# Will this change to a Trainium2 kernel pass its check?

The kernel runs 3 model parts in a row (bertl, mixerl, mpt1b) on the 8 cores of one Trainium2 chip. It is written with Tile and Bass and kept as a source tree under src/, which a build step joins into one file. The check builds it, runs it in the instruction-level simulator with the race detector on, and compares the outputs with a reference. The source before the change passes.

## The change

~~~diff
--- a/src/bertl/ffn.py
+++ b/src/bertl/ffn.py
@@ -29,7 +29,7 @@
             yield from up_part(k, n, h, k["hid_first"], a)
             if (n, h) == (1, 0):
                 put_off_down(k)
-                k.stream.catch_up(9, k.last_gelu)
+                k.stream.catch_up(13, k.last_gelu)
         if n == 2:
             yield Done("first_up")
         for t in range(a, z):
@@ -38,7 +38,7 @@
                 yield send(k, "first", *sends[t])
     yield Done("first_done")
 def lane_rest(k):
-    yield Need("b_first2")
+    yield Need("delta_sent")
     for n in REST:
         yield Need(f"x1_{n}")
         k[f"x1_in{n}"].land()
--- a/src/bertl/norm_m.py
+++ b/src/bertl/norm_m.py
@@ -16,6 +16,8 @@
     total = OwnerSum(k, 96, 7)
     yield total.add_flipped(k["x1c"])
     for n, (a, z) in enumerate(((0, 3), (3, 5), (5, 6))):
+        if n == 1:
+            yield Need("rest_turned")
         yield Need(f"b_first{n}")
         k[f"rs_first{n}"].land()
         for t in range(a, z):
--- a/src/bertl/oproj.py
+++ b/src/bertl/oproj.py
@@ -86,10 +86,11 @@
     yield r.turn()
     yield Need("first_done")
     yield from r.project()
-    k.stream.catch_up(4, k.last_stats)
+    k.stream.catch_up(8, k.last_stats)
     yield r.normalize()
     yield Done("rest_projected")
     yield r.turn_back()
+    yield Done("rest_turned")
     yield from r.share_all()
 def publish(k, n, width):
     x1T, every = k[f"x1T{n}"], k.keep(f"x1_all{n}", k.buf(f"x1_all{n}"))
--- a/src/common/flip.py
+++ b/src/common/flip.py
@@ -3,7 +3,7 @@
 BF16 = mybir.dt.bfloat16
 def flip_tiles(k, every, out):
     for i, copy in enumerate((k.nc.vector.tensor_copy, k.nc.scalar.copy)):
-        copy(out=out[:, :, i * 128 : (i + 1) * 128], in_=flip(k, every[:, i, :], 128))
+        k.last_turned = copy(out=out[:, :, i * 128 : (i + 1) * 128], in_=flip(k, every[:, i, :], 128))
         yield Step(pe=0.55, v=0.75 * (i == 0), s=1.05 * (i == 1), slack=0.7)
 def flip(k, src, rows, blocks=8, strided=False, bank=None):
     ps = (bank or k.banks.misc)((128, blocks, rows), BF16)
--- a/src/common/warm.py
+++ b/src/common/warm.py
@@ -6,11 +6,11 @@
     def __init__(self, k):
         self.k, self.z = k, k.buf("zeros")
         k.nc.vector.memset(self.z, 0.0)
-    def emit(self, n, bank=None):
+    def emit(self, n, bank=None, rhs=None):
         if n:
-            ps = bank() if bank else self.k.banks.single()
+            ps, rhs = bank() if bank else self.k.banks.single(), self.z if rhs is None else rhs
             for _ in range(n):
-                self.k.nc.tensor.matmul(ps, lhsT=self.z[:, :128], rhs=self.z, start=True, stop=True)
+                self.k.nc.tensor.matmul(ps, lhsT=self.z[: rhs.shape[0], :128], rhs=rhs, start=True, stop=True)
     def step(self, n, bank=None):
         self.emit(n, bank)
         return Step(pe=mm(n, 512))
--- a/src/mixerl/channel_ffn.py
+++ b/src/mixerl/channel_ffn.py
@@ -4,21 +4,16 @@
 from src.common.flip import flip
 from src.common.reduce import OwnerSum
 from src.common.weave import Done, Need, Step
-from src.mixerl import channel_norm
 from src.mixerl.config import CRIT, HIDDEN_TILES, K_STEPS, ROWS
 TILES = {"crit": (0, 2), "rest": (2, 6)}
 def crit(k):
     hid, part, turned = (k.keep(f"{b}_crit", k.buf(f"{b}_crit")) for b in ("hid2", "part2", "h2T"))
     yield from turn(k, 0, turned)
-    k.keep("crit_begun", k.last_turned)
-    yield Done("crit_begun")
     for i in range(2):
         for h in range(HIDDEN_TILES):
             rhs, out = lambda j: turned[:, i, j, :], hid[:, h, i : i + 1, :]
             yield from up_unit(k, k["w_cup"], h, 128, rhs, K_STEPS, out, "p (i t) -> p i t", dict(i=1), k["b_fold"])
         if i == 0:
-            channel_norm.send_rest(k, k.last_gelu)
-            yield Done("h2_rest", 2.6, 5.7)
             yield from turn(k, 1, turned)
         yield from down(k, "crit", i, "vs", 8)
         yield send(k, "crit", i, i + 1, 2.3)
@@ -26,7 +21,7 @@
 def turn(k, i, turned):
     yield Need(f"h2_crit{i}")
     k[f"h2_crit{i}_in"].land()
-    k.last_turned = k.nc.vector.tensor_copy(out=turned[:, i, :, :], in_=flip(k, k[f"h2_crit{i}"][:, 0, :], 128))
+    k.nc.vector.tensor_copy(out=turned[:, i, :, :], in_=flip(k, k[f"h2_crit{i}"][:, 0, :], 128))
     yield Step(pe=0.55, v=0.75)
 def rest(k):
     yield Need("h2_rest")
--- a/src/mixerl/channel_norm.py
+++ b/src/mixerl/channel_norm.py
@@ -21,10 +21,9 @@
     ps, mine = flip(k, n, ROWS), k.keep("h2T_rest", k.buf("h2T_rest"))
     nc.vector.tensor_copy(out=mine, in_=ps[:, :, CRIT:])
     yield Step(pe=0.5, v=0.6)
-def send_rest(k, after):
     every = k.keep("h2_rest", k.buf("h2_rest"))
-    arrival = to_all(k, every.rearrange("p r j t -> p r (j t)"), k["h2T_rest"].rearrange("p j t -> p (j t)"), after=after)
-    k.keep("h2_rest_in", arrival)
+    k.keep("h2_rest_in", to_all(k, every.rearrange("p r j t -> p r (j t)"), mine.rearrange("p j t -> p (j t)")))
+    yield Done("h2_rest", 3.0, 5.7)
 def residual(k):
     yield Need("h2_crit1")
     yield Idle("v")
--- a/src/mixerl/token_mix.py
+++ b/src/mixerl/token_mix.py
@@ -13,12 +13,9 @@
     for a in range(0, HIDDEN_TILES, half):
         ps = k.banks.misc((128, half, 128))
         for j in range(a, a + half):
-            last = chain(k, ps[:, j - a, :], [(w_tu[:, r, j * 128 : (j + 1) * 128], hx[:, r, :]) for r in range(CORES)])
-            if j == 0:
-                k.keep("tok_begun", last)
+            chain(k, ps[:, j - a, :], [(w_tu[:, r, j * 128 : (j + 1) * 128], hx[:, r, :]) for r in range(CORES)])
         for j in range(a, a + half):
             nc.scalar.activation(out=uT[:, j, :], in_=ps[:, j - a, :], func=ACT.Gelu_apprx_tanh, bias=k["b_tu"][:, j : j + 1], scale=1.0)
-    k.stream.catch_up(8, k["tok_begun"])
     acc, delta = [k.banks.single((128, n, 128)) for n in (4, 2)], k.buf("delta")
     for i in range(6):
         base, step = TILES[i]
--- a/src/mixerl/token_norm.py
+++ b/src/mixerl/token_norm.py
@@ -8,6 +8,7 @@
     norm.affine(k, h, y0, mean, rstd, k["row_gt"][:ROWS, :], k["row_bt"][:ROWS, :], tmp)
     yield Step(v=4.2)
     k.keep("hx_in", to_owners(k, k.keep("hx", k.buf("hx")), h, "R p (S c) -> S p R c", c=128))
+    k.warmer.emit(9, rhs=h[:, :512])
     yield Done("hx_sent")
     yield Done("hx", 1.8, 1.4)
 
--- a/src/mpt1b/mlp.py
+++ b/src/mpt1b/mlp.py
@@ -11,6 +11,7 @@
     yield Need("n3")
     k["n3_in"].land()
     yield from flip_tiles(k, k["n3_all"], k.keep("n3T", k.buf("n3T")))
+    k.keep("n3_turned", k.last_turned)
     yield Done("n3T")
 def lane(k):
     yield Need("n3T")
--- a/src/mpt1b/plan.py
+++ b/src/mpt1b/plan.py
@@ -2,7 +2,7 @@
 from src.mpt1b.config import CHUNKS, ROWS
 BUFFERS = {
     **{f"w_pup{n}": Buf((128, 4, 1024), "load", "end" if n < 2 else "norm") for n in range(4)},
-    **{f"w_pdown{n}": Buf((128, 2, 2048), "ffn" if n < 1 else "ffn5", "end") for n in range(4)},
+    **{f"w_pdown{n}": Buf((128, 2, 2048), "ffn" if n < 2 else "ffn5", "end") for n in range(4)},
     "n3": Buf((ROWS, 1024), "mffn", "mffn"),
     "n3T": Buf((128, 8, 256), "mffn", "p.down"),
     "n3_all": Buf((128, 2, 1024), "chan", "p.up"),
--- a/src/schedule.py
+++ b/src/schedule.py
@@ -27,10 +27,9 @@
     yield Need("x2_begun")
     sent = [first(0, 1, 2, k["x2_begun"])]
     yield Done("y0_out", 0, 2.9)
-    yield Need("crit_begun")
-    sent += [first(1, 0, 2, k["crit_begun"]), first(2, 512, 1, k["crit_begun"])]
+    yield Need("n3T")
+    sent += [first(1, 0, 2, k["n3_turned"]), first(2, 512, 1, k["n3_turned"])]
     yield Done("y0_out", 0, 5.8)
-    yield Need("n3T")
     for x in sent:
         x.store()
     yield Need("y0_rest")
~~~

## Review

The change touches streams, norm order, a warm-up matmul that reads h, buffer lifetimes and Done/Need names. Which orders does src/schedule.py give the lanes, and where do the x2_begun, n3T and crit_begun names stand there?

~~~text
$ cat -n src/schedule.py | sed -n '1,62p'
1	from concourse import mybir
2	from src.bertl import attention, ffn as bffn, loads as bloads, norm_m, oproj, qkv
3	from src.common.outputs import Outgoing
4	from src.common.warm import Warmer
5	from src.common.weave import Alone, Done, Idle, Need, Weaver
6	from src.mixerl import channel_ffn, channel_norm, fold, loads as mloads, token_mix, token_norm
7	from src.mpt1b import fold as pfold, loads as ploads, mlp, norm as pnorm
8	ENGINES = {mybir.EngineType.PE, mybir.EngineType.Activation, mybir.EngineType.DVE, mybir.EngineType.SP}
9	def spine(k):
10	    yield from norm_m.first(k)
11	    yield from token_norm.lane(k)
12	    yield from token_mix.lane(k)
13	    yield from channel_norm.lane(k)
14	def tail(k):
15	    yield from channel_ffn.finish(k, "crit")
16	    yield from pnorm.lane(k)
17	def side_work(k):
18	    yield Need("columns_b")
19	    yield Need("mix1_sent")
20	    yield Idle("v")
21	    yield mloads.prepare(k)
22	    yield Idle("v")
23	    yield fold.fold(k)
24	def outputs(k):
25	    y0, y1 = k.outs[0], k.outs[1]
26	    first = lambda n, row, step, after: Outgoing(k, k.buf(f"y0_all_first{n}"), k["y0_first"][32 * n : 32 * n + 32, :], y0, ((2, row, step),), after)
27	    yield Need("x2_begun")
28	    sent = [first(0, 1, 2, k["x2_begun"])]
29	    yield Done("y0_out", 0, 2.9)
30	    yield Need("crit_begun")
31	    sent += [first(1, 0, 2, k["crit_begun"]), first(2, 512, 1, k["crit_begun"])]
32	    yield Done("y0_out", 0, 5.8)
33	    yield Need("n3T")
34	    for x in sent:
35	        x.store()
36	    yield Need("y0_rest")
37	    sent = [Outgoing(k, k.buf("y0_all_rest"), k["y0_rest"], y0, ((4, 768, 1),))]
38	    sent.append(Outgoing(k, k.buf("y1_all_crit"), k["y1_crit"], y1, ((2, 1, 2),)))
39	    yield Done("y0_rest_out", 0, 8.5)
40	    yield Need("y1_rest")
41	    last = Outgoing(k, k.buf("y1_all_rest"), k["y1_rest"][32:, :], y1, ((2, 0, 2), (2, 512, 1)))
42	    yield Done("y1_out", 3.0, 5.7)
43	    for x in sent:
44	        x.store()
45	    yield Need("p1")
46	    last.store()
47	def run(k):
48	    with k.tc.manual_schedule(engines=ENGINES):
49	        bloads.load_early(k)
50	        k.warmer = Warmer(k)
51	        qkv.make_room(k)
52	        k.warmer.emit(11)
53	        bloads.load_late(k)
54	        mloads.load_up(k)
55	        ploads.load_up(k)
56	        bloads.load_rows_late(k)
57	        mloads.load_rest(k)
58	        Weaver(k.warmer).run([
59	            spine(k), tail(k), norm_m.rest(k), channel_ffn.finish(k, "rest"), outputs(k), mlp.finish(k),
60	            Alone(attention.lane(k)), channel_ffn.crit(k), channel_norm.residual(k), mlp.turn(k), side_work(k), pfold.lane(k),
61	            oproj.rest(k), bffn.lane_first(k), bffn.lane_rest(k), channel_ffn.rest(k), mlp.lane(k),
62	        ])
~~~

src/schedule.py gives outputs(k) a Need on n3T at line 33. What do catch_up's count and instruction do in src/common/stream.py?

~~~text
$ cat -n src/common/stream.py | sed -n '1,45p'
1	from itertools import groupby
2	from src.common.order import wait_for
3	class Load:
4	    def __init__(self, out, in_, tile=None):
5	        self.out, self.in_, self.tile = out, in_, out if tile is None else tile
6	def issue(k, loads, engine=None):
7	    for x in loads:
8	        (engine or k.nc.sync).dma_start(out=x.out, in_=x.in_)
9	class Stream:
10	    EARLY, LATE = 6, 3
11	    def __init__(self, k):
12	        self.k, self.queue, self.n, self.used = k, [], 0, self.EARLY
13	        self.ring = [k.tc.alloc_semaphore(f"stream{x}") for x in range(self.EARLY)]
14	    def add(self, loads, after=None):
15	        for tile, group in groupby(loads, key=lambda x: id(x.tile)):
16	            self.section(list(group), after)
17	    def section(self, loads, after):
18	        k, tile, turns = self.k, loads[0].tile, {}
19	        done = {}
20	        with k.tc.tile_critical(name=f"load{self.n}", done=done) as section:
21	            for x in loads:
22	                landed = self.ring[self.n % self.used]
23	                self.n += 1
24	                if landed in turns:
25	                    k.nc.sync.wait_ge(landed, 16 * turns[landed])
26	                turns[landed] = turns.get(landed, 0) + 1
27	                k.nc.sync.dma_start(out=x.out, in_=x.in_).then_inc(landed, 16)
28	            done.update({(sem, 16 * n): [tile] for sem, n in turns.items()})
29	        if after is not None:
30	            wait_for(k, section, after, "the links have room then")
31	    def put_off(self, loads):
32	        self.queue += loads
33	    def catch_up(self, n, after):
34	        self.used = self.LATE
35	        self.add(self.queue[:n], after)
36	        del self.queue[:n]
37	def by_partition(k, name, weight):
38	    t = k.keep(name, k.buf(name))
39	    return [Load(t, weight.rearrange("(p j) n -> p j n", p=128))]
40	def by_rows(k, name, weight, parts=1, slot=0):
41	    t = k.keep(name, k.buf(name, slot))
42	    view = weight.rearrange("(j p) n -> p j n", p=128)
43	    n = view.shape[1]
44	    step = n // parts
45	    return [Load(t[:, a : a + step, :], view[:, a : a + step, :], t) for a in range(0, n, step)]
~~~

catch_up takes the first n queued Load entries, groups them by tile, and gates the section on an instruction through wait_for; only 3 of the ring semaphores are used after that. Where in src/ are loads put off, issued and caught up?

~~~text
$ grep -rnE 'put_off|catch_up|stream\.|last_gelu|last_stats|last_turned|tok_begun|crit_begun|n3_turned|put_off_down|Stream\(|by_rows|by_partition|issue\(' src
src/mpt1b/loads.py:10:    k.stream.add(pieces(k, "w_pup", "mpt1b_w_up"))
src/mpt1b/loads.py:11:def put_off_down(k):
src/mpt1b/loads.py:12:    k.stream.put_off(pieces(k, "w_pdown", "mpt1b_w_down"))
src/bertl/norm_m.py:10:        k.stream.catch_up(4, k.last_stats)
src/bertl/inputs.py:13:    issue(k, [Load(k["x1"][:, a:z, :], view[:, a:z, :]) for a, z in ((0, 2), (2, 5))])
src/bertl/attention.py:104:    k.stream.catch_up(14, r.turned)
src/bertl/ffn.py:6:from src.mpt1b.loads import put_off_down
src/bertl/ffn.py:31:                put_off_down(k)
src/bertl/ffn.py:32:                k.stream.catch_up(9, k.last_gelu)
src/bertl/loads.py:5:from src.common.stream import Load, by_partition, by_rows, issue
src/bertl/loads.py:10:    wq, wk, wv = (by_partition(k, f"w_{n}", w[f"bertl_w_{n}"]) for n in "qkv")
src/bertl/loads.py:11:    issue(k, x[:4] + wq + wk + x[4:] + wv)
src/bertl/loads.py:19:    issue(k, by_rows(k, "w_o", w["bertl_w_o"], 2))
src/bertl/loads.py:20:    issue(k, by_rows(k, "w_up", w["bertl_w_up"]) + by_rows(k, "w_down", w["bertl_w_down"]))
src/bertl/loads.py:26:        issue(k, own + [Load(t[n : n + 1, :], k.ins["bertl_b_o"][:].partition_broadcast(1))], k.nc.gpsimd)
src/bertl/loads.py:29:    k.stream.put_off(rows(k, {"row_gm": w["bertl_g_m"], "row_bm": w["bertl_b_m"]}))
src/bertl/oproj.py:89:    k.stream.catch_up(4, k.last_stats)
src/schedule.py:30:    yield Need("crit_begun")
src/schedule.py:31:    sent += [first(1, 0, 2, k["crit_begun"]), first(2, 512, 1, k["crit_begun"])]
src/common/norm.py:11:        self.k.last_stats = self.k.nc.vector.bn_stats(out=self.st[: self.rows, self.n, :], in_=x)
src/common/stream.py:6:def issue(k, loads, engine=None):
src/common/stream.py:31:    def put_off(self, loads):
src/common/stream.py:33:    def catch_up(self, n, after):
src/common/stream.py:37:def by_partition(k, name, weight):
src/common/stream.py:40:def by_rows(k, name, weight, parts=1, slot=0):
src/common/columns.py:12:        issue(k, loads, engine)
src/common/ffn.py:12:    k.last_gelu = k.nc.scalar.activation(out=out, in_=src, func=ACT.Gelu_apprx_tanh, bias=0.0 if bias is None else bias[:, h : h + 1], scale=1.0)
src/common/program.py:16:        self.consts, self.stream = Consts(self), Stream(self)
src/mixerl/channel_ffn.py:13:    k.keep("crit_begun", k.last_turned)
src/mixerl/channel_ffn.py:14:    yield Done("crit_begun")
src/mixerl/channel_ffn.py:20:            channel_norm.send_rest(k, k.last_gelu)
src/mixerl/channel_ffn.py:29:    k.last_turned = k.nc.vector.tensor_copy(out=turned[:, i, :, :], in_=flip(k, k[f"h2_crit{i}"][:, 0, :], 128))
src/mixerl/loads.py:3:from src.common.stream import Load, by_rows
src/mixerl/loads.py:8:    k.stream.add([Load(raw[:, :256], vec[:512].rearrange("(r q) -> r q", r=2), raw), Load(raw[:, 256:], vec[512:].rearrange("(r q) -> r q", r=2), raw)])
src/mixerl/loads.py:9:    k.stream.add(by_rows(k, "w_cup", k.ins["mixerl_w_c0up"], 4))
src/mixerl/loads.py:14:    k.stream.put_off([Load(tu[i * OWN : (i + 1) * OWN, :, :], tile_rows(view, i).rearrange("(r q) d -> q r d", q=OWN), tu) for i in range(6)])
src/mixerl/loads.py:15:    k.stream.put_off(by_rows(k, "w_td", w["mixerl_w_td0"], 4))
src/mixerl/loads.py:16:    k.stream.put_off(rows(k, {"row_gt": w["mixerl_g_t0"], "row_bt": w["mixerl_b_t0"], "row_bcd": w["mixerl_b_c0down"]}))
src/mixerl/loads.py:17:    k.stream.put_off(by_rows(k, "w_cdown", w["mixerl_w_c0down"], 4))
src/mixerl/token_mix.py:18:                k.keep("tok_begun", last)
(41 lines in all)
~~~

The grep over src/ listed catch_up at attention.py 104, norm_m.py 10, ffn.py 32 and oproj.py 89, the one in token_mix.py missing from the 40 printed of 41. How many Load entries does src/mixerl/loads.py queue?

~~~text
$ cat -n src/mixerl/loads.py | sed -n '1,24p'
1	from concourse import mybir
2	from src.common.rows import rows
3	from src.common.stream import Load, by_rows
4	from src.common.tokens import OWN, tile_rows
5	from src.common.weave import Step
6	def load_up(k):
7	    raw, vec = k.keep("td_raw", k.buf("td_raw")), k.ins["mixerl_b_td0"]
8	    k.stream.add([Load(raw[:, :256], vec[:512].rearrange("(r q) -> r q", r=2), raw), Load(raw[:, 256:], vec[512:].rearrange("(r q) -> r q", r=2), raw)])
9	    k.stream.add(by_rows(k, "w_cup", k.ins["mixerl_w_c0up"], 4))
10	def load_rest(k):
11	    w = k.ins
12	    tu = k.keep("w_tu", k.buf("w_tu"))
13	    view = w["mixerl_w_tu0"]
14	    k.stream.put_off([Load(tu[i * OWN : (i + 1) * OWN, :, :], tile_rows(view, i).rearrange("(r q) d -> q r d", q=OWN), tu) for i in range(6)])
15	    k.stream.put_off(by_rows(k, "w_td", w["mixerl_w_td0"], 4))
16	    k.stream.put_off(rows(k, {"row_gt": w["mixerl_g_t0"], "row_bt": w["mixerl_b_t0"], "row_bcd": w["mixerl_b_c0down"]}))
17	    k.stream.put_off(by_rows(k, "w_cdown", w["mixerl_w_c0down"], 4))
18	def prepare(k):
19	    nc, raw = k.nc, k["td_raw"]
20	    ps = k.banks.misc((128, 6), mybir.dt.bfloat16)
21	    for at, cols in ((0, slice(1, 256, 2)), (2, slice(0, 255, 2)), (4, slice(256, 384))):
22	        nc.tensor.transpose(ps[:, at : at + 2], raw[:, cols], k.consts.eye[:2, :2])
23	    nc.vector.tensor_copy(out=k.keep("b_td", k.buf("b_td")), in_=ps)
24	    return Step(pe=0.3, v=0.2)
~~~

How many pieces per weight does src/mpt1b/loads.py queue for w_pdown, and in which order?

~~~text
$ cat -n src/mpt1b/loads.py | sed -n '1,18p'
1	from src.common.stream import Load
2	def pieces(k, name, weight):
3	    view = k.ins[weight].rearrange("(j p) n -> p j n", p=128)
4	    steps, n, loads = view.shape[1] // 4, view.shape[2], []
5	    for x in range(4):
6	        t = k.keep(f"{name}{x}", k.buf(f"{name}{x}"))
7	        loads += [Load(t[:, j, a : a + 1024], view[:, x * steps + j, a : a + 1024], t) for j in range(steps) for a in range(0, n, 1024)]
8	    return loads
9	def load_up(k):
10	    k.stream.add(pieces(k, "w_pup", "mpt1b_w_up"))
11	def put_off_down(k):
12	    k.stream.put_off(pieces(k, "w_pdown", "mpt1b_w_down"))
13	class Parts:
14	    def __init__(self, k, name, n, steps):
15	        self.parts, self.each = [k[f"{name}{x}"] for x in range(n)], steps // n
16	    def __getitem__(self, at):
17	        p, j, cols = at
18	        return self.parts[j // self.each][p, j % self.each, cols]
~~~

pieces() gives w_pdown four loads per tile if the weight has 2048 columns, likely 16; load_rest queues 6, 4, rows of 3 names, then 4. What condition guards catch_up(4) at line 10 of src/bertl/norm_m.py, and what follows b_first in the changed loop?

~~~text
$ cat -n src/bertl/norm_m.py | sed -n '1,35p'
1	from src.bertl.config import EPS
2	from src.common import norm
3	from src.common.reduce import OwnerSum
4	from src.common.weave import Done, Idle, Need, Step
5	def finish(k, which, total, rows):
6	    n2, y0 = k.buf(f"n2_{which}"), k.keep(f"y0_{which}", k.buf(f"y0_{which}"))
7	    v = total.value()
8	    mean, rstd = norm.stats(k, v, rows, EPS)
9	    if which == "rest":
10	        k.stream.catch_up(4, k.last_stats)
11	    norm.affine(k, y0, v, mean, rstd, k["row_gm"][:rows, :], k["row_bm"][:rows, :], n2[:rows, :])
12	    return Step(v=4.2)
13	def first(k):
14	    yield Need("x1c2")
15	    yield Need("rest_projected")
16	    total = OwnerSum(k, 96, 7)
17	    yield total.add_flipped(k["x1c"])
18	    for n, (a, z) in enumerate(((0, 3), (3, 5), (5, 6))):
19	        yield Need(f"b_first{n}")
20	        k[f"rs_first{n}"].land()
21	        for t in range(a, z):
22	            yield total.add_tile(t, k[f"rcv_first{n}"][:, t - a, :])
23	    yield finish(k, "first", total, 96)
24	def rest(k):
25	    yield Need("m_crit_sent")
26	    yield Need("b_rest0")
27	    k["rs_rest0"].land()
28	    rcv, total = k["rcv_rest0"], OwnerSum(k, 64, 5)
29	    yield total.add_flipped(k["x1r"])
30	    for t in range(4):
31	        yield total.add_tile(t, rcv[:, t, :])
32	    yield Need("n3_sent")
33	    yield Idle("v")
34	    yield finish(k, "rest", total, 64)
35	    yield Done("y0_rest")
~~~

In src/bertl/ffn.py, which events does each lane wait for, and who gives b_first?

~~~text
$ cat -n src/bertl/ffn.py | sed -n '1,54p'
1	from src.bertl.config import FIRST, HIDDEN_TILES, K_STEPS, PARTS, REST, WIDTHS
2	from src.common.exchange import to_owners
3	from src.common.ffn import down_unit, up_unit
4	from src.common.tokens import OWN
5	from src.common.weave import Done, Need
6	from src.mpt1b.loads import put_off_down
7	def up_part(k, n, h, hid, at, each=8):
8	    x, w = k[f"x1_all{n}"], WIDTHS[n] // OWN
9	    out = hid[:, h, at : at + w, :].rearrange("p i (r q) -> p r i q", q=OWN)
10	    rhs = lambda j: x[:, :, j, :]
11	    return up_unit(k, k["w_up"], h, w * 128, rhs, K_STEPS, out, "p (r i q) -> p r i q", dict(r=8, q=OWN), k["b_up"], each)
12	def down(k, which, t, who, each=8):
13	    hid, part = k[f"hid_{which}"], k[f"part_{which}"]
14	    return down_unit(k, k["w_down"], lambda j: hid[:, j, t, :], HIDDEN_TILES, 0, part[:, t, :], who, each)
15	def send(k, which, n, a, z, after=None):
16	    rcv = k.keep(f"rcv_{which}{n}", k.buf(f"rcv_{which}{n}"))
17	    k.keep(f"rs_{which}{n}", to_owners(k, rcv, k[f"part_{which}"][:, a:z, :], "R (S q) i c -> S (R q) i c", after, q=OWN))
18	    return Done(f"b_{which}{n}", 2.6 if which == "first" else 5.0, 1.45 * (z - a))
19	def lane_first(k):
20	    sends = {2: (0, 0, 3), 4: (1, 3, 5), 5: (2, 5, 6)}
21	    for n in FIRST:
22	        _, a, z = PARTS[n]
23	        yield Need(f"x1_{n}")
24	        k[f"x1_in{n}"].land()
25	        if n == 0:
26	            for b in ("hid", "part"):
27	                k.keep(f"{b}_first", k.buf(f"{b}_first"))
28	        for h in range(HIDDEN_TILES):
29	            yield from up_part(k, n, h, k["hid_first"], a)
30	            if (n, h) == (1, 0):
31	                put_off_down(k)
32	                k.stream.catch_up(9, k.last_gelu)
33	        if n == 2:
34	            yield Done("first_up")
35	        for t in range(a, z):
36	            yield from down(k, "first", t, "vs")
37	            if t in sends:
38	                yield send(k, "first", *sends[t])
39	    yield Done("first_done")
40	def lane_rest(k):
41	    yield Need("b_first2")
42	    for n in REST:
43	        yield Need(f"x1_{n}")
44	        k[f"x1_in{n}"].land()
45	        if n == REST[0]:
46	            for b in ("hid", "part"):
47	                k.keep(f"{b}_rest", k.buf(f"{b}_rest"))
48	        for h in range(HIDDEN_TILES):
49	            yield from up_part(k, n, h, k["hid_rest"], PARTS[n][1], 4)
50	    for t in range(4):
51	        yield from down(k, "rest", t, "ss", 4)
52	    yield Need("m_crit_landed")
53	    yield send(k, "rest", 0, 0, 4, k["m_crit_landed"])
54	    yield Done("b_rest_sent")
~~~

In src/bertl/oproj.py, which instructions does share_all hold?

~~~text
$ cat -n src/bertl/oproj.py | sed -n '1,80p'
1	from concourse import mybir
2	from src.bertl.config import EPS, FIRST, K_STEPS, OWNED, PARTS, REST, WIDTHS
3	from src.common import norm
4	from src.common.exchange import to_all
5	from src.common.flip import flip
6	from src.common.mm import chain_steps
7	from src.common.tokens import OWN
8	from src.common.weave import Done, Need, Step, mm
9	ALU, IDENTITY = mybir.AluOpType, mybir.ActivationFunctionType.Identity
10	def column(c, tokens):
11	    return c.unsqueeze(2).broadcast_to([128, K_STEPS, tokens])
12	class Rows:
13	    def __init__(self, k, g):
14	        self.k, self.g, self.rows = k, g, OWNED[g]
15	    def turn(self):
16	        k, g, rows = self.k, self.g, self.rows
17	        k[f"mix{g}_in"].land()
18	        self.mixT = k.buf(f"mixT{g}")
19	        ps = flip(k, k[f"mixR{g}"].rearrange("p r f -> p (r f)"), rows)
20	        self.turned = k.nc.vector.tensor_tensor(out=self.mixT, in0=ps, in1=column(k["b_v"], rows), op=ALU.add)
21	        return Step(pe=0.5, v=0.15 + rows * 0.0084)
22	    def steps(self):
23	        k, g = self.k, self.g
24	        return [(k.consts.eye_ones[g], k[f"x_own{g}"])] + [(self.mixT[:, j, :], k["w_o"][:, j, :]) for j in range(K_STEPS)]
25	    def half(self, h):
26	        k, cols = self.k, slice(h * 512, (h + 1) * 512)
27	        if h == 0:
28	            self.halves, self.stats = [k.banks.single()[: self.rows, :] for _ in range(2)], norm.Stats(k, self.rows)
29	        yield from chain_steps(k, self.halves[h], [(lhs, rhs[:, cols]) for lhs, rhs in self.steps()], 512, 3)
30	        self.stats.add(self.halves[h])
31	        yield Step(v=0.7, slack=0.7)
32	    def normalize(self):
33	        k = self.k
34	        mean, rstd = self.stats.finish(EPS)
35	        self.n1 = k.buf(f"n1_{self.g}")
36	        for h, acc in enumerate(self.halves):
37	            norm.normalize(k, self.n1[:, h * 512 : (h + 1) * 512], acc, mean, rstd)
38	        return Step(v=2.7)
39	    def turn_back(self):
40	        self.normed = flip(self.k, self.n1, self.rows)
41	        return Step(pe=0.4)
42	    def share(self, n):
43	        k, (_, a, z), width = self.k, PARTS[n], WIDTHS[n]
44	        x1T, tmp = k.keep(f"x1T{n}", k.buf(f"x1T{n}")), k.buf(f"x1_tmp{n}")
45	        k.nc.vector.tensor_tensor(out=tmp, in0=self.normed[:, :, a * OWN : z * OWN], in1=column(k["g_a"], width), op=ALU.mult)
46	        k.nc.vector.tensor_tensor(out=x1T, in0=tmp, in1=column(k["b_a"], width), op=ALU.add)
47	        yield Step(pe=0.2, v=1.0)
48	        yield from publish(k, n, width)
49	class HalfRows(Rows):
50	    def project(self):
51	        k, n = self.k, self.rows
52	        self.acc, self.stats = k.banks.single(), norm.Stats(k, 2 * n)
53	        for j, (lhs, rhs) in enumerate(self.steps()):
54	            for h in range(2):
55	                out = self.acc[h * n : (h + 1) * n, :]
56	                k.nc.tensor.matmul(out, lhsT=lhs, rhs=rhs[:, h * 512 : (h + 1) * 512], start=j == 0, stop=j == K_STEPS)
57	            if j % 3 == 2:
58	                yield Step(pe=mm(3, 512))
59	        self.stats.add(self.acc)
60	        yield Step(v=0.7, slack=0.7)
61	    def normalize(self):
62	        k, n, s = self.k, self.rows, self.stats
63	        k.nc.vector.tensor_copy(out=s.st[:n, 1, :], in_=s.st[n : 2 * n, 0, :])
64	        s.rows, s.n = n, 2
65	        s.finish(EPS)
66	        k.nc.vector.tensor_copy(out=s.mv[n : 2 * n, :], in_=s.mv[:n, :])
67	        self.n1 = k.buf(f"n1_{self.g}")
68	        norm.normalize(k, self.n1, self.acc, s.mv[:, 0:1], s.mv[:, 3:4])
69	        return Step(v=2.6)
70	    def turn_back(self):
71	        self.normed = flip(self.k, self.n1, 128, 4)
72	        return Step(pe=0.3)
73	    def share_all(self):
74	        k, n, x1T = self.k, self.rows, self.k.buf("x1T_rest")
75	        for j in range(K_STEPS):
76	            src = self.normed[:, j % 4, j // 4 * n : (j // 4 + 1) * n].rearrange("p (a t) -> p a t", a=len(REST))
77	            k.nc.scalar.activation(out=x1T[:, :, j, :], in_=src, func=IDENTITY, bias=k["b_a"][:, j : j + 1], scale=k["g_a"][:, j : j + 1])
78	        yield Step(s=2.2)
79	        for i, part in enumerate(REST):
80	            k.keep(f"x1T{part}", x1T[:, i, :, :])
~~~

oproj.py sends turn_back as a flip on PE; norm_m line 10 acts for "rest" only, so the catch-ups come as 14, ffn 9, oproj 4, token_mix, rest 4, in unproven order. In src/mixerl/token_mix.py, where does delta_sent stand, and from which banks come the accumulators?

~~~text
$ cat -n src/mixerl/token_mix.py | sed -n '1,34p'
1	from concourse import mybir
2	from src.common.exchange import to_owners
3	from src.common.mm import chain
4	from src.common.tokens import CORES, TILES
5	from src.common.weave import Done, Need, Step, mm
6	from src.mixerl.config import HIDDEN_TILES
7	ALU, ACT = mybir.AluOpType, mybir.ActivationFunctionType
8	def lane(k):
9	    yield Need("hx")
10	    k["hx_in"].land()
11	    nc, hx, w_tu, w_td = k.nc, k["hx"], k["w_tu"], k["w_td"]
12	    uT, half = k.buf("uT"), HIDDEN_TILES // 2
13	    for a in range(0, HIDDEN_TILES, half):
14	        ps = k.banks.misc((128, half, 128))
15	        for j in range(a, a + half):
16	            last = chain(k, ps[:, j - a, :], [(w_tu[:, r, j * 128 : (j + 1) * 128], hx[:, r, :]) for r in range(CORES)])
17	            if j == 0:
18	                k.keep("tok_begun", last)
19	        for j in range(a, a + half):
20	            nc.scalar.activation(out=uT[:, j, :], in_=ps[:, j - a, :], func=ACT.Gelu_apprx_tanh, bias=k["b_tu"][:, j : j + 1], scale=1.0)
21	    k.stream.catch_up(8, k["tok_begun"])
22	    acc, delta = [k.banks.single((128, n, 128)) for n in (4, 2)], k.buf("delta")
23	    for i in range(6):
24	        base, step = TILES[i]
25	        tokens = slice(base, base + 127 * step + 1, step)
26	        chain(k, acc[i // 4][:, i % 4, :], [(w_td[:, j, tokens], uT[:, j, :]) for j in range(HIDDEN_TILES)])
27	        if i in (3, 5):
28	            a, z = i // 4 * 4, i + 1
29	            bias = k["b_td"][:, a:z].unsqueeze(2).broadcast_to([128, z - a, 128])
30	            nc.vector.tensor_tensor(out=delta[:, a:z, :], in0=acc[i // 4], in1=bias, op=ALU.add)
31	    yield Step(pe=mm(56, 128) + 0.6, v=1.0)
32	    k.keep("delta_in", to_owners(k, k.keep("deltaR", k.buf("deltaR")), delta, "R (S q) i c -> S (i q) R c", i=6))
33	    yield Done("delta_sent")
34	    yield Done("delta", 1.8, 1.4)
~~~

token_mix.py gives delta_sent at line 33 after two single tiles at line 22. Hazards open: the warm-up's single tile in token_norm.py against other open singles, and lane_rest running later than before. Where does src/common/ffn.py open singles and take the hold?

~~~text
$ cat -n src/common/ffn.py | sed -n '1,27p'
1	from concourse import mybir
2	from src.common.mm import chain, chain_steps
3	from src.common.weave import Hold, Step, mm
4	ACT = mybir.ActivationFunctionType
5	def gelu_cost(n):
6	    return 0.28 + n / 1200
7	def up_unit(k, weight, h, n, rhs, steps, out, pattern, sizes, bias=None, each=8):
8	    yield Hold("single", True)
9	    ps = k.banks.single()
10	    yield from chain_steps(k, ps[:, :n], [(weight[:, j, h * 128 : (h + 1) * 128], rhs(j)) for j in range(steps)], n, each)
11	    src = ps[:, :n].rearrange(pattern, **sizes)
12	    k.last_gelu = k.nc.scalar.activation(out=out, in_=src, func=ACT.Gelu_apprx_tanh, bias=0.0 if bias is None else bias[:, h : h + 1], scale=1.0)
13	    yield Step(s=gelu_cost(n), slack=gelu_cost(n) + 0.5)
14	    yield Hold("single", False)
15	def down_unit(k, weight, lhs, steps, column, out, who, each=8):
16	    yield Hold("pair", True)
17	    ps = k.banks.pair()
18	    for h in range(2):
19	        chain(k, ps[:, h, :], [(lhs(j), weight[:, j, column + h * 512 : column + (h + 1) * 512]) for j in range(steps)])
20	        if h or each < 8:
21	            yield Step(pe=mm(steps * (1 if each < 8 else 2), 512))
22	    for h in range(2):
23	        src, dst = ps[:, h, :], out[:, h * 512 : (h + 1) * 512]
24	        k.last_copy = k.nc.vector.tensor_copy(out=dst, in_=src) if who[h] == "v" else k.nc.scalar.copy(out=dst, in_=src)
25	    cost = {e: 0.65 * who.count(e) for e in "vs"}
26	    yield Step(slack=max(cost.values()) + 0.3, **cost)
27	    yield Hold("pair", False)
~~~

up_unit sits within a single hold. In src/mixerl/token_norm.py, what is h, and does any yield split the send from the new warm-up?

~~~text
$ cat -n src/mixerl/token_norm.py | sed -n '1,12p'
1	from src.common import norm
2	from src.common.exchange import to_owners
3	from src.common.weave import Done, Step
4	from src.mixerl.config import EPS, ROWS
5	def lane(k):
6	    y0, tmp, h = k["y0_first"], k.buf("nt"), k.buf("h_t")
7	    mean, rstd = norm.stats(k, y0, ROWS, EPS)
8	    norm.affine(k, h, y0, mean, rstd, k["row_gt"][:ROWS, :], k["row_bt"][:ROWS, :], tmp)
9	    yield Step(v=4.2)
10	    k.keep("hx_in", to_owners(k, k.keep("hx", k.buf("hx")), h, "R p (S c) -> S p R c", c=128))
11	    yield Done("hx_sent")
12	    yield Done("hx", 1.8, 1.4)
~~~

In the rows helper, how many Load entries stand for each named row, which decides whether 13 and 8 end on tile borders?

~~~text
$ grep -rnE . src/common/rows.py
1:from src.common.stream import Load
2:def rows(k, vectors, parts=96):
3:    for name, v in vectors.items():
4:        t = k.keep(name, k.buf(name))
5:        yield Load(t[:parts, :], v[:].partition_broadcast(parts), t)
~~~

Each row name is one Load, and h is the h_t tile made in token_norm.py line 6. Still open are the room in the arena, and the buffers of lane_rest when it starts later. Does the changed kernel pass?

## Verdict

1. The change moves w_pdown loads forward, delays lane_rest to delta_sent, sends h2_rest earlier, sends two y0 pieces after n3T, adds rest_turned and warms PE with h.
2. Loads: 2 + 6 + 4 + 3 + 4 + 16 = 35 entries (16 likely, the weight's shape was not read). Old takes: 14, 9, 4, 8; new: 14, 13, 8. The 13 takes bcd, four cdown, w_pdown0 and w_pdown1, which plan.py now begins at ffn; the 8 takes w_pdown2 and w_pdown3 after first_done (oproj.py 87), so their ffn5 span still fits.
3. Waits: rest_turned comes one step after rest_projected, in a lane that norm_m does not feed. delta_sent (token_mix.py 33) does not need lane_rest. The after instructions n3_turned and last_stats are traced earlier than their users, so no cycle shows.
4. Banks: the warm-up takes a single after rest_projected, when HalfRows' accumulator has been read; lane_rest no longer has a single open there or at token_mix.py 22.
5. Warm-up: h is written by norm.affine before it; both operands are sliced to its rows, and nothing reads the result.
6. Heaviest risk: lane_rest reads its buffers later. lane_rest stands ahead in schedule.py line 61, and an overlap of its buffers is not shown; this stays open, likely harmless. Arena room was not computed either.

Forecast: passes.

## The check

~~~text
tile_stack_bertl_mixerl_mpt1b.py: 49 modules, 1615 lines
Relative error of output 0 in the simulator: 4.077e-03
Relative error of output 1 in the simulator: 5.289e-03
Relative error of output 2 in the simulator: 6.015e-03
1 passed
~~~

## What the pass rests on

The check passed, with relative errors of 4.077e-03, 5.289e-03 and 6.015e-03. It did not show why. Catch_up(13) in ffn.py now loads w_pdown1 while hid_first and x1_all buffers still serve later units. Does the kernel fail when w_pdown1's span begins at ffn5 again?

The span in src/mpt1b/plan.py line 5 keeps w_pdown1 apart from buffers that end at ffn, such as hid_first and x1_all2. catch_up(13) loads w_pdown1 during the second part of lane_first, and later units still write and read those buffers. With the span from ffn5, the arena may place w_pdown1 on one of them. The load is then traced between uses of the older buffer, so it has to wait for the last of them, and if one of them depends on the load, Tile's scheduler should find waits for tile slots that never end.

~~~diff
--- a/src/mpt1b/plan.py
+++ b/src/mpt1b/plan.py
@@ -2,7 +2,7 @@
 from src.mpt1b.config import CHUNKS, ROWS
 BUFFERS = {
     **{f"w_pup{n}": Buf((128, 4, 1024), "load", "end" if n < 2 else "norm") for n in range(4)},
-    **{f"w_pdown{n}": Buf((128, 2, 2048), "ffn" if n < 2 else "ffn5", "end") for n in range(4)},
+    **{f"w_pdown{n}": Buf((128, 2, 2048), "ffn" if n < 1 else "ffn5", "end") for n in range(4)},
     "n3": Buf((ROWS, 1024), "mffn", "mffn"),
     "n3T": Buf((128, 8, 256), "mffn", "p.down"),
     "n3_all": Buf((128, 2, 1024), "chan", "p.up"),
~~~

A deadlock at the build is likely, with text on tile slots or releases around w_pdown1 and a buffer ending at ffn; a conflicting read in the simulator is the second possibility.

~~~text
tile_stack_bertl_mixerl_mpt1b.py: 49 modules, 1615 lines
Relative error of output 0 in the simulator: 4.077e-03
Relative error of output 1 in the simulator: 5.289e-03
Relative error of output 2 in the simulator: 6.015e-03
1 passed
~~~

The span did not decide it: with w_pdown1 from ffn5 the kernel passed with the same three relative errors, so the forecast was wrong. What is left is the count of queued loads, 35, against the catch-ups. Does a take of 3 at oproj.py line 89 leave one piece of w_pdown3 unloaded?

The change takes 14, 13 and 8 entries, which is 35, the length of the queue if w_pdown gives 16. The last catch_up(4) in norm_m.py line 10 then finds an empty queue and covers a shortfall of up to four. With 3 in place of 8 the takes are 14 + 13 + 3 + 4 = 34, so the last piece, w_pdown3[:, 1, 1024:], is never loaded. mlp.lane multiplies by w_pdown3, so the read should meet bytes that were not written through that tensor.

~~~diff
--- a/src/bertl/oproj.py
+++ b/src/bertl/oproj.py
@@ -86,7 +86,7 @@
     yield r.turn()
     yield Need("first_done")
     yield from r.project()
-    k.stream.catch_up(8, k.last_stats)
+    k.stream.catch_up(3, k.last_stats)
     yield r.normalize()
     yield Done("rest_projected")
     yield r.turn_back()
~~~

Likely a bad read in the simulator: an uninitialized or potentially conflicting read of w_pdown3 by a matmul of mlp.lane. No deadlock and no race report is expected.

~~~text
tile_stack_bertl_mixerl_mpt1b.py: 49 modules, 1615 lines
E   concourse.bass_interp.WorkerFailure: Worker process crashed during simulation: 1 (exit code 1), 2 (exit code 1), 3 (exit code 1), 4 (exit code 1), 5 (exit code 1), 6 (exit code 1), 7 (exit code 1), 8 (exit code 1)
E   Worker 1 raised RuntimeError: Attempt to read data for sbuf tensor w_pdown3_89_1186 (id: 94) accessed memory that's potentially conflicting with
E     - kT_17_149 (debug: Some(OpDebugInfo(OpDebugInfoData { op_name: None, tensorizer_id: None, filename: Some("tile_stack_bertl_mixerl_mpt1b.py"), lineno: Some(59), bass_funcname: Some("common_arena__Arena.tile"), kernel_name: Some("test_tile_stack_bertl_mixerl_mpt1b:timed_kernel"), 
E     - kT_21_156 (debug: Some(OpDebugInfo(OpDebugInfoData { op_name: None, tensorizer_id: None, filename: Some("tile_stack_bertl_mixerl_mpt1b.py"), lineno: Some(59), bass_funcname: Some("common_arena__Arena.tile"), kernel_name: Some("test_tile_stack_bertl_mixerl_mpt1b:timed_kernel"), 
E    [len(self.mem_ids) = 171]
E   caused by RuntimeError: in instruction I-2353: OpDebugInfo(OpDebugInfoData { op_name: None, tensorizer_id: None, filename: Some("tile_stack_bertl_mixerl_mpt1b.py"), lineno: Some(630), bass_funcname: Some("common_mm__chain"), kernel_name: Some("test_tile_stack_bertl_mixerl_mpt1b:timed_kernel"), 
E   (The other workers' errors are in this exception's `raised`, and on stderr.)
1 failed
~~~

## Why

The changed kernel passed, and the runs isolate one part of the reason. Stream.catch_up in src/common/stream.py takes queued loads in order; the changed takes are 14, 13 and 8, then up to 4 in src/bertl/norm_m.py. With 3 in place of 8 in src/bertl/oproj.py, a matmul's read of w_pdown3 met memory potentially conflicting with kT tiles, which fits a last piece never loaded. The runs do not isolate the moved h2_rest send, delta_sent, rest_turned or the warm-up on h.

The first try slipped in going from a span that allowed an overlap to a likely failure: with w_pdown1 starting at ffn5 in src/mpt1b/plan.py, the kernel passed with the same three errors.

In these runs, catch-ups whose takes covered the whole queue held, and the shortened take failed at a read of w_pdown3.

Read before the verdict: src/schedule.py:1-62, src/common/stream.py:1-45, src/mixerl/loads.py:1-24, src/mpt1b/loads.py:1-18, src/bertl/norm_m.py:1-35, src/bertl/ffn.py:1-54, src/bertl/oproj.py:1-80, src/mixerl/token_mix.py:1-34, src/common/ffn.py:1-27, src/mixerl/token_norm.py:1-12.
